# Will this change to a Trainium2 kernel pass its check?

The kernel runs 3 model parts in a row (pythia, gemma, granited) on the 8 cores of one Trainium2 chip. It is written with Tile and Bass and kept as a source tree under src/, which a build step joins into one file. The check builds it, runs it in the instruction-level simulator with the race detector on, and compares the outputs with a reference. The source before the change passes.

## The change

~~~diff
--- a/src/common/plan.py
+++ b/src/common/plan.py
@@ -19,24 +19,20 @@
     "gemma": {
         **stack(36864, w_qkv=18432, xT=18432, wo=9216, wr=9216, w0=24576, qkv=18432, mixT=16384, q=8192),
         **stack(184320, low=5920, att=12384),
-        **stack(0, hid3=18432, hid0=18432, hid2=18432, hid1=18432),
+        **stack(0, w_down=41472, hid=9216, part=9216, landing=18432, mine=4608),
         **stack(116736, h2=18432, w1=24576, w2=24576),
-        **stack(190240, x1T=4096, mlp=8288, tok=928, first=2176, xs=2304, x1=2656),
-        **stack(135168, down1=8064),
-        **stack(159744, out=18432),
-        **stack(82944, mine=5632),
+        **stack(190240, mlp=6752, x1T=4096),
+        **stack(202624, tok=928, first=2176, xs=2304, x1=2656),
     },
     "granited": {
-        **stack(0, gu01=16384, xm=2048, q0=12288, act=6144, gu00=16384, small=2048, o0=8192, q1=8192, gain=2048),
-        **stack(73728, gu10=16384, gu11=16384, d00=8192, d01=8192, d10=8192, d11=8192, recv2=3968),
-        **stack(143232, k0=8192, v1=8192),
-        **stack(159744, k1=8192, o1=8192),
-        **stack(178176, recv=6144, const=18304, kv1=4096),
-        **stack(159744, rows=4096),
-        **stack(63488, v0=8192),
-        **stack(130656, kv0=4096),
-        **stack(156192, xt=1024),
-        **stack(184320, gain_rows=4096),
+        **stack(92160, s0=8192, s1=8192, kv_raw=4096, kv=4096),
+        **stack(135168, s3=8192, s4=8192, s5=8192),
+        **stack(116736, s6=8192, s7=8192, small=2048),
+        **stack(0, s8=8192, s9=8192, s10=8192, s11=8192, s12=8192, s13=8192, s14=8192, s15=8192, s16=8192, s17=8192),
+        **stack(82944, recv2=3968, gain_rows=4096),
+        **stack(86912, rows=4096),
+        **stack(159744, const=18304, recv=6144),
+        **stack(184320, act=6144, xm=2048, gain=2048, xt=1024),
     },
 }
 LIVE = (
@@ -46,13 +42,13 @@
     "pythia: sum y recv spare land res late, gemma: w_qkv first xT wo wr w0 qkv att xs",
     "pythia: y, gemma: w_qkv first xT wo wr w0 qkv mixT q low att xs",
     "gemma: wo wr w0 h2 mixT low x1T mlp tok first xs x1 w2",
-    "gemma: hid3 hid0 hid2 hid1 wo wr w0 h2 w1 w2 low x1T mlp tok first xs x1, shared: shared",
-    "gemma: hid1 hid2 hid3 wo w0 down1 out mine tok first xs x1, granited: q0 k0 const",
-    "gemma: hid2 hid3 wo w0 down1 out mine tok first xs x1, granited: q0 k0 o0 v0 const",
-    "gemma: hid3 wo w0 down1 out mine tok first xs x1, granited: q0 k0 o0 v0 gu00 xt act small gain kv0 const recv",
-    "gemma: out mine tok first xs x1, granited: q0 k0 o0 v0 gu00 gu01 xm recv2 xt act small gain kv0 const recv",
-    "granited: gu01 xm q0 act gu00 small o0 q1 gain gu10 gu11 d00 d01 d10 d11 recv2 k0 v1 k1 o1 kv1 const recv,"
-    "shared: shared",
+    "gemma: w_down hid wr w0 h2 w1 w2 low x1T mlp tok first xs x1, shared: shared",
+    "gemma: w_down hid wr h2 w1 w2 low x1T mlp tok first xs x1, granited: s0 s1 kv_raw, shared: shared",
+    "gemma: w_down hid wr h2 w2 low x1T mlp tok first xs x1, granited: s0 s1 kv_raw s3 s4 s5, shared: shared",
+    "gemma: w_down hid part landing mine x1T tok first xs x1, granited: s0 s1 kv_raw kv s3 s4 s5 s6 s7 small recv2"
+    " gain_rows const recv act xm gain xt, shared: shared",
+    "granited: s0 s1 kv_raw kv s3 s4 s5 s6 s7 small s8 s9 s10 s11 s12 s13 s14 s15 s16 s17 recv2 rows const recv act"
+    " xm gain, shared: shared",
 )
 BANKS = {
     "pythia": {
@@ -63,7 +59,8 @@
     "gemma": {
         "xT": (0, 1, 6), "k": (2,), "v": (3,), "rot": (7,), "q": (4, 5), "scores": (6,), "probs": (1,), "mix": (7,),
         "gain": (7, 2), "warm": (4, 5, 5, 5), "row": (1,), "y": (2, 3), "mean_y": (0,), "mean_x": (6,), "x1T": (0, 7),
-        "r2": (6,), "unit": (4, 5, 2, 3), "unit_relay": (2, 3, 4, 5, 0, 1), "down": (6, 7), "mean_z": (0,),
+        "r2": (6,), "unit": (4, 5, 2, 3), "unit_relay": (2, 3, 4, 5, 0, 1),
+        "down": (5, 0), "row_z": (1,), "mean_z": (1,),
     },
     "granited": {"s": (6,), "kt": (5, 0), "mm": (1, 2, 3), "small": (4,)},
 }
--- a/src/gemma/config.py
+++ b/src/gemma/config.py
@@ -8,6 +8,8 @@
 FF = 9216
 FC = FF // N_CORES
 NG = 3
+NF = 3 * NG
+CW = 384
 EPS = 1e-6
 ROOT_D = 1.0 / 48.0
 CAP = 50.0
@@ -22,7 +24,7 @@
         "g_m": (ALL,),
         "w_gate": (None, ALL),
         "w_up": (None, ALL),
-        "w_down": (None, ALL),
+        "w_down": (ALL, None),
         "g_m2": (ALL,),
     }
 
--- a/src/gemma/down.py
+++ b/src/gemma/down.py
@@ -1,44 +1,62 @@
-from src.common.base import F32, P
+from functools import partial
+from src.common.base import ALU, F32, P
 from src.common.exchange import open_block, row_halves
 from src.common.handover import store
 from src.common.matmul import accumulate
+from src.common.order import Weave
 from src.common.vector import add_scaled, times
-from src.gemma.config import COLS, D, NG, NT
+from src.gemma.config import COLS, CW, D, NF, NT
 from src.gemma.consts import row_gain
 from src.gemma.oproj import my_share, scale, share
 from src.gemma.plan import allocate_down
-ORDER = [(r, g, j) for some in (range(6), (6, 7)) for g in range(NG) for r in some for j in range(3)]
-def product(k, t):
-    z = k.bank("down", [P, COLS])
-    accumulate(k.nc, z[:], [(k.hid[t, g][:, r, j, :], k.w_down[9 * r + 3 * g + j]) for r, g, j in ORDER])
-    my_share(k, t, "z", z[:])
-    k.last_part = times(k.nc, k.zg[t % 2][:], z[:], k.g_m2[:])
+CHUNKS = D // CW
+def product(k, t, c):
+    part, cols = k.part[t % 2], slice(CW * c, CW * c + CW)
+    if c == 0:
+        k.ex_out.release(part)
+    z, w, at = k.bank("down", [P, CW]), k.w_down[c // 2], slice(CW * (c % 2), CW * (c % 2) + CW)
+    accumulate(k.nc, z[:], [(k.hid[t, f // 3][:, f % 3, :], w[:, f, at]) for f in range(NF)])
+    k.nc.scalar.copy(part[:, cols], z[:])
+    if c == CHUNKS - 1:
+        k.ex_out.broadcast(k.landing[t][:], part[:], rearrange="R p (S f) -> S p R f", sizes=dict(f=COLS))
+def collect(k, t):
+    got, two = k.landing[t], k.sum2
+    add = lambda out, a, b: k.nc.vector.tensor_tensor(out=out, in0=a, in1=b, op=ALU.add)
+    add(two[:], got[:, 0:2], got[:, 2:4])
+    for r in (4, 6):
+        add(two[:], two[:], got[:, r : r + 2])
+    z = two[:, 0]
+    add(z, z, two[:, 1])
+    my_share(k, t, "z", z)
+    times(k.nc, k.zg[t % 2][:], z, k.g_m2[:])
+    share(k, t, "z")
 def finish(k, t):
     add_scaled(k.nc, k.out_mine[t][:], k.zg[t % 2][:], scale(k, t, "z"), k.x1[:, t, :])
-    rows = k.out_rows[t]
+    rows = k.landing[t]
     if t:
         k.ex_out.root(rows, k.out_mine[t][:], lambda rank: rows[:, rank, :])
     else:
         k.ex_out.all_gather(row_halves(lambda rank, part: rows[part, rank, :], k.out_mine[t]), rows, 32)
 def store_tile(k, t):
-    store(k, k.nc.sync, slice(P * t, P * t + P), slice(0, D), k.out_rows[t][:].rearrange("p r c -> p (r c)"))
+    store(k, k.nc.sync, slice(P * t, P * t + P), slice(0, D), k.landing[t][:].rearrange("p r c -> p (r c)"))
 def next_rows(k):
-    return k.out_rows[0][0:32].rearrange("p r c -> p (r c)")[:, 0:2048]
-def down(k):
+    return k.landing[0][0:32].rearrange("p r c -> p (r c)")[:, 0:2048]
+def down(k, behind_products):
     allocate_down(k)
-    k.map.free("xs")
-    k.g_m2 = row_gain(k, k.map.tile("xs", "g_m2", [P, COLS], F32), 1)
-    k.ex_out = open_block(k, "gemma_out", [k.rows["z"], *k.out_rows], 2 * NT, 6)
-    for t in range(NT):
-        product(k, t)
-        share(k, t, "z")
-        if t:
-            finish(k, t - 1)
-        else:
-            k.ex_hid.settle()
-        yield
-def finish_last(k):
-    finish(k, NT - 1)
-    for t in range(2, NT):
-        store_tile(k, t)
+    k.g_m2 = row_gain(k, k.map.tile("x1T", "g_m2", [P, COLS], F32), 1)
+    k.ex_out = open_block(k, "gemma_out", [k.rows["z"], *k.landing], 3 * NT, 6)
+    behind = {2: collect, 4: finish}
+    def piece(t, c):
+        product(k, t, c)
+        if t and c in behind:
+            behind[c](k, t - 1)
+        if t > 1 and c == 1:
+            store_tile(k, t - 2)
+        if (t, c) == (NT - 1, CHUNKS - 1):
+            behind_products()
+    def end():
+        finish(k, NT - 1)
+        store_tile(k, NT - 2)
+    pieces = [partial(piece, t, c) for t in range(NT) for c in range(CHUNKS)]
+    return Weave([*pieces, partial(collect, k, NT - 1), end, partial(store_tile, k, NT - 1)])
 
--- a/src/gemma/gate_up.py
+++ b/src/gemma/gate_up.py
@@ -4,13 +4,12 @@
 from src.common.vector import gelu, times
 from src.gemma.config import NT
 NAMES = ("w_gate", "w_up")
-BUFFERS = 5
 class Unit:
     def __init__(self, k, g, t, n, use):
         self.k, self.g, self.t, self.b = k, g, t, k.gu[n % 2]
         self.ps = {name: k.bank(use, [P, 3, P]) for name in NAMES}
         self.r2 = k.r2[:, t : t + 1, :].to_broadcast([P, 3, P])
-        self.h = k.hid_mine[n % BUFFERS]
+        self.h = k.hid[t, g]
     def matmuls(self, name, j):
         k, g, t = self.k, self.g, self.t
         main, rest, f = k.w_all[name, g][:, :, P * j : P * j + P], k.w_rest[name], P * (3 * g + j)
@@ -57,19 +56,10 @@
         relay.wait("dve", gelu)
         relay.wait("dve", up)
         relay.finished(relay.signal("dve", unit.product()), [unit.b["gelu"], unit.b["up"], unit.h])
-def send_hidden(k, g, t, n):
-    k.ex_hid.everyone(k.hid[t, g][:], k.hid_mine[n % BUFFERS][:], "R p j q -> S p R j q")
-def later_groups(k):
+def later_groups(k, behind_group):
     k.gu_relay = Relay(k, "gate_up", ("pe", "dve", "act"))
-    k.loads.advance()
-    n = NT
     for g in (1, 2):
         for t in range(NT):
-            if n >= BUFFERS:
-                k.ex_hid.release(k.hid_mine[n % BUFFERS])
-            gate_up_relay(k, g, t, n)
-            send_hidden(k, g, t, n)
-            n += 1
-        if g == 1:
-            k.loads.advance()
+            gate_up_relay(k, g, t, NT * g + t)
+        behind_group()
 
--- a/src/gemma/loads.py
+++ b/src/gemma/loads.py
@@ -1,7 +1,7 @@
 from functools import partial
 from src.common.base import N_CORES, P
 from src.common.stream import Batches, Load, in_steps, whole
-from src.gemma.config import COLS
+from src.gemma.config import COLS, CW, NF
 def projections(k):
     rows = lambda name: k.ins[name].rearrange("(p k) c -> p k c", p=P)
     k_and_v = [in_steps(k.wk, rows("w_k"), 6), in_steps(k.wv, rows("w_v"), 6)]
@@ -33,20 +33,15 @@
     src = k.ins[name].rearrange("(R q) c -> R q c", q=COLS)[:, 0:256, cols].rearrange("R (p j) c -> p R j c", j=2)
     pieces = [(r, j) for r in range(0, N_CORES, step) for j in range(2)]
     return [Load([w], [(dst[:, r : r + step, j, :], src[:, r : r + step, j, :]) for r, j in pieces])]
-def down(k, region, count):
-    k.map.free(region)
-    rows, loads = k.ins["w_down"].rearrange("(n i p) c -> n p i c", p=P, i=2), []
-    for _ in range(count):
-        n = len(k.w_down) // 2
-        w = k.map.tile(region, f"w_down{n}", [P, 2, COLS])
-        k.w_down += [w[:, 0, :], w[:, 1, :]]
-        loads.append(whole(w, rows[n]))
-    return loads
+def down(k, n):
+    w = k.map.tile("w_down", f"w_down{n}", [P, NF, 2 * CW])
+    k.w_down.append(w)
+    return [in_steps(w, k.ins["w_down"].rearrange("(f p) c -> p f c", p=P)[:, :, 2 * CW * n : 2 * CW * (n + 1)], 3)]
 def batches(k):
     gate_up = lambda g, step: [partial(main_rows, k, name, g, step) for name in ("w_gate", "w_up")]
     first = [partial(projections, k), partial(small_gains, k)]
     units = [partial(tables, k), partial(output_weights, k), partial(rest, k, "w_gate"), partial(rest, k, "w_up")]
     units += [*gate_up(0, 2), *gate_up(1, 8), *gate_up(2, 8)]
-    units += [partial(down, k, *place) for place in (("wo", 8), ("w0", 21), ("down1", 7))]
-    return Batches(k.stream, "gemma", first + units, (2, 5, 1, 2, 3, 1, 1))
+    units += [partial(down, k, n) for n in range(3)]
+    return Batches(k.stream, "gemma", first + units, (2, 5, 1, 2, 5))
 
--- a/src/gemma/middle.py
+++ b/src/gemma/middle.py
@@ -3,7 +3,7 @@
 from src.common.order import run
 from src.gemma.config import NT
 from src.gemma.consts import column_gains, row_gain, warm
-from src.gemma.gate_up import gate_up, send_hidden
+from src.gemma.gate_up import gate_up
 from src.gemma.oproj import mlp_input, mlp_scale, output_projection, residual, share
 from src.gemma.plan import allocate_hidden, allocate_mlp
 def output_projections(k, a3):
@@ -40,7 +40,7 @@
     residual(k, 2)
     share(k, 1, "x")
 def first_group(k):
-    allocate_hidden(k, range(3))
+    allocate_hidden(k)
     s0, s1, s2, s3 = (mlp_scale(k, t) for t in range(NT))
     u0, u1, u2 = (gate_up(k, 0, t, t) for t in range(3))
     run(u0, 1)
@@ -62,25 +62,17 @@
     run(u1)
     run(u2, 3)
     run(s2, 1)
-    allocate_hidden(k, (3,))
     for block in (k.ex_kv, k.ex_mix, k.ex_h):
         block.settle()
-    k.map.free("x1T")
-    k.hid_mine += k.map.tiles("x1T", "hid_mine_", 2, [P, 3, P])
     u3 = gate_up(k, 0, 3, 3)
-    k.ex_hid = open_block(k, "gemma_hid", list(k.hid.values()), 12, 5)
     k.map.free("w2")
     k.loads.advance()
-    send_hidden(k, 0, 0, 0)
-    send_hidden(k, 0, 1, 1)
     run(u3, 1)
     run(s2)
     run(u2)
-    send_hidden(k, 0, 2, 2)
     run(u3, 1)
     run(s3, 1)
     run(u3, 1)
     run(s3)
     run(u3)
-    send_hidden(k, 0, 3, 3)
 
--- a/src/gemma/oproj.py
+++ b/src/gemma/oproj.py
@@ -9,7 +9,7 @@
     square_sum(k.nc, values, k.junk[:, 0 : values.shape[1]], ROOT_D, k.tok[t]["mine"][:, i : i + 1])
 def share(k, t, n):
     nc, i = k.nc, MEANS.index(n)
-    ps = k.bank("row", [1, P])
+    ps = k.bank("row_z" if n == "z" else "row", [1, P])
     nc.tensor.matmul(ps[:], k.tok[t]["mine"][:, i : i + 1], k.consts.ident32[:], start=True, stop=True)
     row = k.row[n][32 * t : 32 * t + 1, :]
     k.last_row = nc.scalar.copy(row, ps[:])
--- a/src/gemma/plan.py
+++ b/src/gemma/plan.py
@@ -69,18 +69,19 @@
     k.r2 = m.tile("mlp", "r2", [P, NT, P], F32)
     k.diag = m.tile("low", "diag", [P, P], F32)
     gate = m.tile("mlp", "gate", [P, 3, P], F32)
-    gelu, up = m.tiles("mlp", "gelu", 2, [P, 3, P]), m.tiles("mlp", "up", 1, [P, 3, P])
-    up.append(m.tile("low", "up1", [P, 3, P]))
+    gelu, up = m.tiles("mlp", "gelu", 2, [P, 3, P]), m.tiles("mlp", "up", 2, [P, 3, P])
     k.gu = [{"gate": gate, "gelu": gelu[i], "up": up[i]} for i in range(2)]
-    k.hid_mine = m.tiles("mlp", "hid_mine", 3, [P, 3, P])
-def allocate_hidden(k, tiles):
-    for t in tiles:
+def allocate_hidden(k):
+    for t in range(NT):
         for g in range(NG):
-            k.hid[t, g] = k.map.tile(f"hid{t}", f"hid{t}{g}", [P, N_CORES, 3, P])
+            k.hid[t, g] = k.map.tile("hid", f"hid{t}{g}", [P, 3, P])
 def allocate_down(k):
     m = k.map
-    k.out_rows = m.tiles("out", "out_rows", NT, [P, N_CORES, COLS])
+    m.free("x1T", "xs")
+    k.part = m.tiles("part", "part", 2, [P, D])
+    k.landing = m.tiles("landing", "landing", NT, [P, N_CORES, COLS])
     k.out_mine = m.tiles("mine", "out_mine", NT, [P, COLS])
     k.zg = m.tiles("mine", "zg", 2, [P, COLS], F32)
-    k.row["z"], k.rows["z"] = m.tile("mine", "row_z", [P, P], F32), m.tile("mine", "rows_z", [P, P], F32)
+    k.sum2 = m.tile("xs", "sum2", [P, 2, COLS], F32)
+    k.row["z"], k.rows["z"] = m.tile("x1T", "row_z", [P, P], F32), m.tile("x1T", "rows_z", [P, P], F32)
 
--- a/src/granited/attention.py
+++ b/src/granited/attention.py
@@ -34,17 +34,18 @@
                 out = ps[32 * j : 32 * j + 32, c, 0:129]
                 blockwise(k.nc, out, qx[rows, lo : lo + 32], kt[rows, b, 0:129], i == 0, i == 7)
     return ps
-def projections(k, l, xt, gain, wkv, beside_norm):
+def projections(k, l, xt, gain, wkv):
     v, s, c = k.nc.vector, k.nc.scalar, k.const
     g = gram(k, xt)
     xg, parts = scaled_input(k, xt, gain, g, BATCH)
-    wkv = beside_norm() or wkv
+    k.beside.run(1)
     (wq,) = of(k, l, "wq")
     ps, ms = qkv_matmuls(k, xg, wq, wkv, lambda: mean_square(k, parts, c["ones"][:]))
     r = rstd(k, ms)
     qkv = act(k, "qkv", [128, 3, BATCH])
     s.copy(qkv[:], ps[:])
     s.preload_act_table(ACTF.Exp)
+    k.beside.run(1)
     rot, rot_k = rotate(k, qkv)
     if l == 0:
         k.loads.advance(k.last_rotated)
@@ -85,17 +86,18 @@
                     first, last = (cc, h, i) == (0, 0, 0), (cc, h, i) == (1, 1, 3)
                     blockwise(k.nc, mix[32 * j : 32 * j + 32, :], probs, values, first, last)
     return mix
-def attention(k, l, xt, gain, wkv, beside_norm=lambda: None, beside_scores=lambda: None):
+def attention(k, l, xt, gain, wkv):
     v, s, t = k.nc.vector, k.nc.scalar, k.nc.tensor
-    qkv, r = projections(k, l, xt, gain, wkv, beside_norm)
+    qkv, r = projections(k, l, xt, gain, wkv)
+    k.beside.run(1)
     s_ps = scores(k)
-    beside_scores()
     vx = new_values(k, qkv, r)
     bias, sums, pn, tot, rinv, pr = (small(k, name, 1) for name in ("bias", "sums", "pn", "tot", "rinv", "pr"))
     row_shift(k.nc, bias[:], s_ps[:, :, 0:129])
     p = act(k, "p", [128, 2, 128])
     exp_rows(k.nc, p[:], s_ps[:, :, 0:128], bias[:], total=sums[:])
     exp_rows(k.nc, pn[:], s_ps[:, 0, 128:129], bias[:])
+    k.beside.run(1)
     spread_probs(k, p)
     v.tensor_add(tot[:], sums[:], pn[:])
     v.reciprocal(rinv[:], tot[:])
@@ -114,5 +116,6 @@
     k.loads.advance(gate)
     mg = k.recv["mg", l % 2]
     k.ex.all_gather(lambda rank: [(mg[64 * g0 : 64 * g0 + 64, rank, :], send[:, g0, :]) for g0 in range(2)], mg, 32)
+    k.beside.run(2)
     return mg
 
--- a/src/granited/keys.py
+++ b/src/granited/keys.py
@@ -24,7 +24,7 @@
     bank_pipeline(k.keys_relay, "key_blocks", steps, banks, [kc, ident])
 def join_kv(k, layer):
     wk, wv = of(k, layer, "wk", "wv")
-    t = k.map.turn("kv1" if layer else "kv0", "wkv", [128, KCH, 2 * E], n=1)
+    t = k.map.turn("kv", "wkv", [128, KCH, 2 * E], n=1)
     k.nc.scalar.copy(t[:, :, 0:E], wk[:])
     k.nc.gpsimd.tensor_copy(t[:, :, E:], wv[:])
     return t
--- a/src/granited/layers.py
+++ b/src/granited/layers.py
@@ -13,22 +13,21 @@
     build_early(k)
     build_patterns(k)
     zero_backgrounds(k)
-def take_input(k, x):
+def prepare(k):
+    k.ex = open_block(k, "granited", list(k.recv.values()), 4 * LAYERS - 1, 2)
+    key_blocks(k, 0, BLOCKS)
+    k.loads.advance()
+    k.gains = transpose_rows(k, k.gain_rows[:], "const", "gains")
+def prepare_norm(k):
+    build_rotations(k)
+    build_late(k)
+    k.gain_a, k.wkv = gain_tile(k, "g_a", 0), join_kv(k, 0)
+def first_attention(k, x):
     own_columns(k, k.own[:], x, OWN)
-    k.gains = transpose_rows(k, k.gain_rows[:], "const", "gains")
+    k.nc.scalar.preload_act_table(ACTF.Sqrt)
     k.xt = transpose_rows(k, x, "xt", "xt_in")
-    k.gain_a = gain_tile(k, "g_a", 0)
-def first_attention(k, beside_scores):
-    k.ex = open_block(k, "granited", list(k.recv.values()), 4 * LAYERS - 1, 2)
-    k.nc.scalar.preload_act_table(ACTF.Sqrt)
-    def beside_norm():
-        key_blocks(k, 0, BLOCKS)
-        wkv = join_kv(k, 0)
-        build_rotations(k)
-        return wkv
-    mg = attention(k, 0, k.xt, k.gain_a, None, beside_norm, beside_scores)
+    mg = attention(k, 0, k.xt, k.gain_a, k.wkv)
     k.xr = transpose_own(k)
-    build_late(k)
     return mg
 def layer(k, l):
     gain = gain_tile(k, "g_a", l)
--- a/src/granited/loads.py
+++ b/src/granited/loads.py
@@ -2,9 +2,11 @@
 from src.common.stream import Batches, Load, whole
 from src.granited.config import E, HID, KCH, LAYERS, OWN
 from src.granited.plan import place
-PLAN = (3, 2, 2, 2, 3, 2, 3, 3, 3, 2, 3, 3, 2)
+PLAN = (3, 3, 2, 1, 1, 1, 1, 0, 8, 3, 3, 2, 2, 3)
 def tile(k, name, layer, shape):
-    out = k.streamed[name, layer] = k.map.turn(place(name, layer), name, [128] + shape, n=1)
+    region = place(name, layer)
+    k.map.free(region)
+    out = k.streamed[name, layer] = k.map.tile(region, f"{name}_{layer}", [128] + shape)
     return out
 def of(k, layer, *names):
     return [k.streamed[name, layer] for name in names]
@@ -13,7 +15,9 @@
 def wq(k, l):
     return [whole(tile(k, "wq", l, [KCH, 256]), rows(k, "w_q", l))]
 def wkv(k, l):
-    return [whole(tile(k, name, l, [KCH, E]), rows(k, "w_" + name[1], l)) for name in ("wk", "wv")]
+    for name in ("wk", "wv"):
+        k.streamed[name, l] = k.map.turn("kv_raw", name, [128, KCH, E], n=1)
+    return [whole(k.streamed[name, l], rows(k, "w_" + name[1], l)) for name in ("wk", "wv")]
 def kc(k, l):
     src = k.ins["k_past"][l].rearrange("b o (q s) e -> (b o q) s e", q=4)
     out = tile(k, "kc", l, [64 * E])
--- a/src/granited/mlp.py
+++ b/src/granited/mlp.py
@@ -31,6 +31,7 @@
     s.preload_act_table(ACTF.Sqrt)
     hid = act(k, "hid", [128, 128])
     v.scalar_tensor_tensor(out=hid[:], in0=th[:], scalar=1.0, in1=zu[:], op0=ALU.add, op1=ALU.mult)
+    k.beside.run(1)
     ht = k.bank("mm", [128, 128], BF16)
     gate = t.transpose(ht[:], hid[:], k.consts.ident[:])
     k.loads.advance(gate)
@@ -40,6 +41,7 @@
     at = lambda rank, row: 32 * (rank % 4) + row // 4
     place = lambda rank, rows: hg[at(rank, rows.start) : at(rank, rows.stop), rank // 4, :]
     k.ex.all_gather(row_halves(place, send), hg, 32)
+    k.beside.run(2)
     return hg
 def down(k, l, hg):
     ps = k.bank("mm", [128, 2, BATCH])
--- a/src/granited/plan.py
+++ b/src/granited/plan.py
@@ -1,16 +1,22 @@
 from src.common.arena import Map
 from src.common.base import F32
 from src.common.layer import Layer
+from src.common.order import Weave
 from src.granited.config import BATCH, D, KCH, KT_PITCH, LAYERS, OWN
+UNITS = ("kc", "wq", "vc", "wo", "wgu0", "wgu1", "wgu2", "wgu3", "wd0", "wd1")
+SLOTS = (
+    (0, 1, 3, 4, 5, 6, 7, 0, 1, 3),
+    (4, 8, 9, 10, 11, 12, 13, 5, 6, 7),
+    (0, 1, 3, 14, 15, 16, 17, 4, 8, 9),
+)
 def place(name, layer):
-    n = layer % 2
-    fixed = {"wk": "q0", "wv": "q0", "vc": "v1" if layer else "v0"}
-    two = {"wq": "q%d", "kc": "k%d", "wo": "o%d", "wd0": "d%d0", "wd1": "d%d1"}
-    two.update({"wgu0": "gu%d0", "wgu1": "gu%d0", "wgu2": "gu%d1", "wgu3": "gu%d1"})
-    return fixed[name] if name in fixed else two[name] % n
+    return f"s{SLOTS[layer][UNITS.index(name)]}"
 def begin(program, ins, out):
     k = Layer(program, Map(program.arena, "granited"), ins, out)
-    m, c, k.streamed = k.map, {}, {}
+    k.const, k.recv, k.streamed, k.beside = {}, {}, {}, Weave()
+    return k
+def allocate(k):
+    m, c = k.map, k.const
     k.gain_rows = m.tile("gain_rows", "gain_rows", [2 * LAYERS, D])
     for name, shape in (
         ("kt", [BATCH, KT_PITCH]), ("angles", [2, 32]), ("mask", [BATCH]), ("ones", [128]),
@@ -22,13 +28,10 @@
     c["wide"], c["one"] = m.tile("const", "wide", [1, 2, 4, 32]), m.tile("const", "one", [1, 1])
     c["cs"] = m.tile("const", "cos_sin", [128, 2], F32)
     k.own = m.tile("const", "x_own", [BATCH, OWN])
-    k.const = c
-    k.recv = {}
     for name, region, shape in (
         ("mg", "recv", [8, 2 * BATCH]), ("xm", "xm", [KCH, BATCH]), ("hg", "recv", [2, KCH * BATCH]),
         ("xa", "recv2", [KCH, BATCH]),
     ):
         for l in range(2):
             k.recv[name, l] = m.tile(region, f"{name}_{l}", [128] + shape)
-    return k
 
--- a/src/granited/residual.py
+++ b/src/granited/residual.py
@@ -28,6 +28,7 @@
     k.ex.all_gather(row_halves(place, send), dst, 32)
     new = k.map.turn("recv2", "xr", [128, 2, BATCH], F32)
     add_scaled(k.nc, new[:], ps[:], 0.5, xr[:])
+    k.beside.run(2)
     return new
 def open_output(k):
     k.out_rows = k.map.tile("rows", "out_rows", [BATCH, D])
--- a/src/schedule.py
+++ b/src/schedule.py
@@ -2,7 +2,7 @@
 from src.common.relay import Relay
 from src.gemma import loads as gemma_loads
 from src.gemma import plan as gemma_plan
-from src.gemma.down import down, finish_last, next_rows, store_tile
+from src.gemma.down import CHUNKS, down, next_rows
 from src.gemma.gate_up import later_groups
 from src.gemma.heads import attention, first_pair, first_tile, k_and_v, open_kv, second_pair
 from src.gemma.middle import first_group, output_projections
@@ -10,7 +10,7 @@
 from src.granited import plan as granited_plan
 from src.granited.config import LAYERS
 from src.granited.consts import load_small
-from src.granited.layers import behind_attention, constants, first_attention, layer, take_input
+from src.granited.layers import behind_attention, constants, first_attention, layer, prepare, prepare_norm
 from src.pythia import loads as pythia_loads
 from src.pythia import plan as pythia_plan
 from src.pythia.down import down as pythia_down
@@ -52,24 +52,22 @@
 def gemma_to_granited(program, g, ins, out):
     k = granited_plan.begin(program, ins, out)
     k.loads, k.keys_relay = granited_loads.batches(k), Relay(k, "keys", ("pe", "dve", "act"))
+    k.loads.advance()
+    later_groups(g, k.loads.advance)
+    granited_plan.allocate(k)
     load_small(k)
-    later_groups(g)
-    tiles = down(g)
-    run(tiles, 1)
-    k.loads.advance(g.last_part)
+    work = down(g, k.loads.advance)
     constants(k)
-    run(tiles, 1)
-    k.loads.advance(g.last_part)
-    store_tile(g, 0)
-    run(tiles, 1)
-    k.loads.advance(g.last_part)
-    store_tile(g, 1)
-    run(tiles)
-    k.loads.advance(g.last_part)
-    take_input(k, next_rows(g))
-    mix = first_attention(k, lambda: finish_last(g))
+    work.run(CHUNKS)
+    prepare(k)
+    work.run(3)
+    prepare_norm(k)
+    work.run(4)
+    k.beside = work
+    mix = first_attention(k, next_rows(g))
+    behind_attention(k, 0, mix)
+    work.run()
     g.ex_out.settle()
-    behind_attention(k, 0, mix)
     return k
 def schedule(program, ins, outs):
     p = pythia_stages(program, ins["pythia"], outs[0])
~~~

## Review

The diff moves part of the gemma down products beside granited layer 0 and re-plans the memory, starting with src/common/plan.py. First question: how are stack offsets, LIVE rows and the banks defined in src/common/plan.py before the change, and what does the file check about overlap?

~~~text
$ cat -n src/common/plan.py | sed -n '1,80p'
1	SBUF_BYTES = 212480
2	ALIGN = 32
3	def stack(at, **sizes):
4	    out = {}
5	    for name, size in sizes.items():
6	        assert size % ALIGN == 0, (name, size)
7	        out[name] = (at, size)
8	        at += size
9	    assert at <= SBUF_BYTES, (out, at)
10	    return out
11	REGIONS = {
12	    "shared": stack(210688, shared=1792),
13	    "pythia": {
14	        **stack(0, wup=51200, hmT=20480, head=89600),
15	        **stack(161280, att=28960, hid=10240, mix=3072, early=4480, late=2656),
16	        **stack(0, sum=16384, y=20480),
17	        **stack(55296, part=16384, dn=66560, recv=20480, spare=2560, land=19456, res=9504),
18	    },
19	    "gemma": {
20	        **stack(36864, w_qkv=18432, xT=18432, wo=9216, wr=9216, w0=24576, qkv=18432, mixT=16384, q=8192),
21	        **stack(184320, low=5920, att=12384),
22	        **stack(0, hid3=18432, hid0=18432, hid2=18432, hid1=18432),
23	        **stack(116736, h2=18432, w1=24576, w2=24576),
24	        **stack(190240, x1T=4096, mlp=8288, tok=928, first=2176, xs=2304, x1=2656),
25	        **stack(135168, down1=8064),
26	        **stack(159744, out=18432),
27	        **stack(82944, mine=5632),
28	    },
29	    "granited": {
30	        **stack(0, gu01=16384, xm=2048, q0=12288, act=6144, gu00=16384, small=2048, o0=8192, q1=8192, gain=2048),
31	        **stack(73728, gu10=16384, gu11=16384, d00=8192, d01=8192, d10=8192, d11=8192, recv2=3968),
32	        **stack(143232, k0=8192, v1=8192),
33	        **stack(159744, k1=8192, o1=8192),
34	        **stack(178176, recv=6144, const=18304, kv1=4096),
35	        **stack(159744, rows=4096),
36	        **stack(63488, v0=8192),
37	        **stack(130656, kv0=4096),
38	        **stack(156192, xt=1024),
39	        **stack(184320, gain_rows=4096),
40	    },
41	}
42	LIVE = (
43	    "pythia: wup hmT head att hid mix early late",
44	    "pythia: wup hmT dn att hid mix early late",
45	    "pythia: sum y part dn recv spare land res hid mix late, gemma: w_qkv first",
46	    "pythia: sum y recv spare land res late, gemma: w_qkv first xT wo wr w0 qkv att xs",
47	    "pythia: y, gemma: w_qkv first xT wo wr w0 qkv mixT q low att xs",
48	    "gemma: wo wr w0 h2 mixT low x1T mlp tok first xs x1 w2",
49	    "gemma: hid3 hid0 hid2 hid1 wo wr w0 h2 w1 w2 low x1T mlp tok first xs x1, shared: shared",
50	    "gemma: hid1 hid2 hid3 wo w0 down1 out mine tok first xs x1, granited: q0 k0 const",
51	    "gemma: hid2 hid3 wo w0 down1 out mine tok first xs x1, granited: q0 k0 o0 v0 const",
52	    "gemma: hid3 wo w0 down1 out mine tok first xs x1, granited: q0 k0 o0 v0 gu00 xt act small gain kv0 const recv",
53	    "gemma: out mine tok first xs x1, granited: q0 k0 o0 v0 gu00 gu01 xm recv2 xt act small gain kv0 const recv",
54	    "granited: gu01 xm q0 act gu00 small o0 q1 gain gu10 gu11 d00 d01 d10 d11 recv2 k0 v1 k1 o1 kv1 const recv,"
55	    "shared: shared",
56	)
57	BANKS = {
58	    "pythia": {
59	        "warm": (3,), "ga": (6,), "rot": (2,), "norm": (4, 5, 6, 7), "norm3": (6, 7, 6), "qkv": (0, 1, 2, 3, 4, 5),
60	        "qkt": (0, 1, 5, 6), "scores": (2,), "probs": (3,), "values": (7,), "mix": (6,), "bup": (6,),
61	        "up": (4, 5, 0, 1), "down": (0, 1, 2, 3), "sums": (4, 5),
62	    },
63	    "gemma": {
64	        "xT": (0, 1, 6), "k": (2,), "v": (3,), "rot": (7,), "q": (4, 5), "scores": (6,), "probs": (1,), "mix": (7,),
65	        "gain": (7, 2), "warm": (4, 5, 5, 5), "row": (1,), "y": (2, 3), "mean_y": (0,), "mean_x": (6,), "x1T": (0, 7),
66	        "r2": (6,), "unit": (4, 5, 2, 3), "unit_relay": (2, 3, 4, 5, 0, 1), "down": (6, 7), "mean_z": (0,),
67	    },
68	    "granited": {"s": (6,), "kt": (5, 0), "mm": (1, 2, 3), "small": (4,)},
69	}
70	def check():
71	    for line in LIVE:
72	        used = []
73	        for part in line.split(","):
74	            layer, names = part.strip().split(":")
75	            used += [(*REGIONS[layer][name], f"{layer} {name}") for name in names.split()]
76	        used.sort()
77	        for (a, size, one), (b, _, other) in zip(used, used[1:]):
78	            assert a + size <= b, f"{one} overlaps {other}: {line}"
~~~

plan.py lines 3-78 showed that regions are fixed byte ranges and that LIVE only checks listed names, so real release is elsewhere. The new act at 184320 overlaps low at 184320 and mlp at 190240. Question: where are Map, Weave, open_block, release and settle defined, and who uses them?

~~~text
$ grep -rnE 'class |def (open_block|release|settle|root|everyone|broadcast|all_gather|transpose_rows|own_columns|bank|turn|free|advance|run)\b' src/common
src/common/handover.py:5:def own_columns(k, dst, rows, width):
src/common/reduce.py:2:class ColumnSums:
src/common/reduce.py:24:class TokenSums:
src/common/layer.py:5:class Program:
src/common/layer.py:14:class Layer:
src/common/arena.py:11:class Arena:
src/common/arena.py:15:    def bank(self, n, shape, dtype=F32, name="ps"):
src/common/arena.py:18:class Map:
src/common/arena.py:34:    def turn(self, region, name, shape, dtype=BF16, n=2):
src/common/arena.py:42:    def free(self, *regions):
src/common/arena.py:47:    def bank(self, use, shape, dtype=F32):
src/common/stream.py:4:class Load(NamedTuple):
src/common/stream.py:12:class Stream:
src/common/stream.py:35:class Batches:
src/common/stream.py:39:    def advance(self, after=None):
src/common/relay.py:2:class Relay:
src/common/order.py:7:def run(steps, count=None):
src/common/order.py:15:class Weave:
src/common/order.py:20:    def run(self, n=None):
src/common/consts.py:3:class Constants:
src/common/exchange.py:5:class Exchange:
src/common/exchange.py:8:def open_block(k, name, outs, arrivals, lanes, pile=False):
src/common/exchange.py:12:class Block:
src/common/exchange.py:28:    def turn(self):
src/common/exchange.py:44:    def settle(self, keep=0):
src/common/exchange.py:47:    def release(self, tile):
src/common/exchange.py:55:    def broadcast(self, dst, src, to=None, **pattern):
src/common/exchange.py:63:    def everyone(self, dst, src, pattern):
src/common/exchange.py:84:    def root(self, dst, src, slot):
src/common/exchange.py:90:    def all_gather(self, halves, landing, packets):
~~~

The grep located exchange.py, arena.py, order.py and stream.py as owners of the used calls. The diff opens gemma_out with 3 * NT = 12 arrivals and 6 lanes while granited opens its own block with 2 lanes. Question: how does exchange.py count arrivals, and what does release(part) wait for before part is overwritten?

~~~text
$ cat -n src/common/exchange.py | sed -n '1,80p'
1	import concourse.bass as bass
2	from src.common.base import GROUP, N_CORES
3	from src.common.routes import BY_XOR, TO_ROOT, arms, engines, route
4	RING = 59
5	class Exchange:
6	    def __init__(self, tc):
7	        self.tc, self.blocks = tc, []
8	def open_block(k, name, outs, arrivals, lanes, pile=False):
9	    blocks = k.exchange.blocks
10	    blocks.append(Block(k.exchange.tc, name, outs, arrivals, lanes, pile, first=not blocks))
11	    return blocks[-1]
12	class Block:
13	    def __init__(self, tc, name, outs, arrivals, lanes, pile, first):
14	        self.tc, self.pile = tc, pile
15	        n = RING if first else arrivals + lanes
16	        self.block = tc.collective(replica_groups=GROUP, shared_outs=[o[:] for o in outs], sems=n, stream=name)
17	        self.cc = self.block.__enter__()
18	        slots = list(self.cc.sems)[n - arrivals - lanes :]
19	        self.arrivals, self.lanes = slots[:arrivals], slots[arrivals:]
20	        self.unread = []
21	        self.expected = {}
22	    def arrival(self):
23	        sem = self.arrivals.pop(0)
24	        self.expected[id(sem)] = 0
25	        return sem
26	    def landed(self, sem, acquire):
27	        return self.cc.wait_inc(sem, self.expected.pop(id(sem)), acquire=[a[:] for a in acquire])
28	    def turn(self):
29	        self.lanes.append(self.lanes.pop(0))
30	    def _lane(self):
31	        lane = self.lanes[0]
32	        if not self.pile:
33	            self.turn()
34	            while any(u[0] is lane for u in self.unread):
35	                self.settle_oldest()
36	        return lane
37	    def settle_oldest(self):
38	        lane = self.unread[0][0]
39	        mine = [u for u in self.unread if u[0] is lane]
40	        self.unread = [u for u in self.unread if u[0] is not lane]
41	        count = sum(u[1] for u in mine)
42	        sources = [source for u in mine for source in u[2]]
43	        self.cc.wait_inc(lane, count, acquire_for_writing=sources, block_collective=True)
44	    def settle(self, keep=0):
45	        while len(self.unread) > keep:
46	            self.settle_oldest()
47	    def release(self, tile):
48	        while any(source.tensor.name == tile[:].tensor.name for u in self.unread for source in u[2]):
49	            self.settle_oldest()
50	    def _sent(self, lane, count, sources):
51	        if self.block is not None:
52	            self.block.__exit__(None, None, None)
53	            self.block = None
54	        self.unread.append((lane, count, sources))
55	    def broadcast(self, dst, src, to=None, **pattern):
56	        arrived, lane = to or self.arrivals.pop(0), self._lane()
57	        inc = self.cc.remote_dma_broadcast_einops(dst, src, remote_sem=arrived, local_sem=lane, **pattern)
58	        self._sent(lane, self.tc.nc.gpsimd.remote_dma_broadcast_local_sem_inc, [src])
59	        if to is None:
60	            self.cc.wait_inc(arrived, inc, acquire=[dst])
61	        else:
62	            self.expected[id(to)] += inc
63	    def everyone(self, dst, src, pattern):
64	        self.broadcast(dst, src, repeat=pattern)
65	    def direct(self, sends, landing, packets=None):
66	        arrived, lane = self.arrivals.pop(0), self._lane()
67	        due, sent = [], set()
68	        for rank, chip in arms(self.tc):
69	            due = due or arriving(sends, chip)
70	            mine = [(route(chip[rank], chip[to], mask), chip[to], dst, src) for to, mask, dst, src in sends(rank, chip)]
71	            self.cc.remote_dma_fused([transfer(*one, arrived, packets) for one in mine], local_sem=lane)
72	            sent.add(sum(engines(mask) for mask, *_ in mine))
73	            if len(set(due)) > 1 and due[rank]:
74	                self.cc.wait_inc(arrived, due[rank], acquire=[landing[:]])
75	        (count,) = sent
76	        self._sent(lane, count, [src for *_, src in mine])
77	        if len(set(due)) == 1:
78	            self.cc.wait_inc(arrived, due[0], acquire=[landing[:]])
79	    def to_mate(self, dst, src, landing):
80	        self.direct(lambda rank, chip: [(rank ^ 1, None, dst(rank), src(rank))], landing)
~~~

The grep also placed Map.turn, Map.free and Map.bank at arena.py lines 18-47. From the diff's changed tile and free calls: what happens when a tile is placed on bytes that overlap another live region, for instance act over low and mlp?

~~~text
$ cat -n src/common/arena.py | sed -n '1,60p'
1	from src.common.base import BF16, BYTES, F32
2	from src.common.plan import ALIGN, BANKS, REGIONS, check
3	BANK_BYTES = 2048
4	def tile_bytes(shape, dtype):
5	    size = BYTES[dtype]
6	    for n in shape[1:]:
7	        size *= n
8	    return (size + ALIGN - 1) // ALIGN * ALIGN
9	def by_slice(steps, tiles):
10	    return [(tile, i) for (a, b), tile in zip(steps, tiles) for i in range(b - a)]
11	class Arena:
12	    def __init__(self, sbuf, psum):
13	        check()
14	        self.sbuf, self.psum, self.made = sbuf, psum, 0
15	    def bank(self, n, shape, dtype=F32, name="ps"):
16	        self.made += 1
17	        return self.psum.tile(list(shape), dtype, name=f"{name}_{self.made}", offset=n * BANK_BYTES)
18	class Map:
19	    def __init__(self, arena, layer):
20	        self.arena, self.regions, self.banks = arena, REGIONS[layer], BANKS.get(layer, {})
21	        self.used, self.turns = dict.fromkeys(self.regions, 0), {}
22	        self.calls = dict.fromkeys(self.banks, 0)
23	    def _reserve(self, region, name, size):
24	        start, room = self.regions[region]
25	        at = self.used[region]
26	        assert at + size <= room, (region, name, at, size, room)
27	        self.used[region] = at + size
28	        return start + at
29	    def tile(self, region, name, shape, dtype=BF16):
30	        at = self._reserve(region, name, tile_bytes(shape, dtype))
31	        return self.arena.sbuf.tile(list(shape), dtype, name=name, offset=at)
32	    def tiles(self, region, name, n, shape, dtype=BF16):
33	        return [self.tile(region, f"{name}{i}", shape, dtype) for i in range(n)]
34	    def turn(self, region, name, shape, dtype=BF16, n=2):
35	        size = tile_bytes(shape, dtype)
36	        if (region, name) not in self.turns:
37	            self.turns[region, name] = [self._reserve(region, name, n * size), size, 0]
38	        at, room, count = ring = self.turns[region, name]
39	        assert size <= room, (region, name, size, room)
40	        ring[2] += 1
41	        return self.arena.sbuf.tile(list(shape), dtype, name=name, offset=at + count % n * room)
42	    def free(self, *regions):
43	        for region in regions:
44	            self.used[region] = 0
45	            for key in [k for k in self.turns if k[0] == region]:
46	                del self.turns[key]
47	    def bank(self, use, shape, dtype=F32):
48	        banks = self.banks[use]
49	        n = banks[self.calls[use] % len(banks)]
50	        self.calls[use] += 1
51	        return self.arena.bank(n, shape, dtype, use)
~~~

exchange.py showed release(part) settles lanes, oldest first, until no unread send has that tile as its source, and that broadcast without to makes later accesses to its destination wait for the arrival. arena.py showed placement by fixed offset, banks included. Hazards: row_z and mean_z share bank 1 with mm, down shares 5 and 0 with kt; landing is written twice; early s slots lie on the bytes of gemma's w0, w1 and h2. Question: which banks live across the new beside.run points in attention.py?

~~~text
$ cat -n src/granited/attention.py | sed -n '1,80p'
1	from src.common.base import ACTF, ALU, BF16, F32
2	from src.common.matmul import accumulate, blockwise
3	from src.common.order import apart
4	from src.common.softmax import exp_rows, row_shift
5	from src.common.vector import add_scaled
6	from src.granited.config import BATCH, E, GRP, KCH
7	from src.granited.loads import of
8	from src.granited.norm import gram, mean_square, rstd, scaled_input, small
9	def act(k, name, shape, dtype=BF16):
10	    return k.map.turn("act", name, shape, dtype, n=1)
11	def qkv_matmuls(k, xg, wq, wkv, between):
12	    ps = k.bank("mm", [128, 3, BATCH])
13	    for c in range(KCH):
14	        for j in range(2):
15	            w = wq[:, c, 128 * j : 128 * j + 128]
16	            blockwise(k.nc, ps[:, j, :], w, xg[:, c, :], c == 0 and j == 0, c == KCH - 1)
17	    mid = between()
18	    accumulate(k.nc, ps[:, 2, :], [(wkv[:, c, :], xg[:, c, :]) for c in range(KCH)], first=False, skip_group_check=True)
19	    return ps, mid
20	def rotate(k, qkv):
21	    ps = k.bank("mm", [128, GRP, BATCH])
22	    ps_k = k.bank("small", [128, BATCH])
23	    for g in range(GRP):
24	        blockwise(k.nc, ps[:, g, :], k.const[f"rot_q{g % 2}"][:], qkv[:, g // 2, :], g == 0, True)
25	    k.last_rotated = accumulate(k.nc, ps_k[:], [(k.const["rot_k"][:], qkv[:, 2, :])])
26	    return ps, ps_k
27	def scores(k):
28	    qx, kt, ps = k.const["qx"], k.const["kt"], k.bank("s", [128, 2, 512])
29	    for i in range(8):
30	        for j in range(4):
31	            for c in range(2):
32	                b, rows = 8 * j + i, slice(64 * c, 64 * c + 64)
33	                lo = 32 * b - 4 * i
34	                out = ps[32 * j : 32 * j + 32, c, 0:129]
35	                blockwise(k.nc, out, qx[rows, lo : lo + 32], kt[rows, b, 0:129], i == 0, i == 7)
36	    return ps
37	def projections(k, l, xt, gain, wkv, beside_norm):
38	    v, s, c = k.nc.vector, k.nc.scalar, k.const
39	    g = gram(k, xt)
40	    xg, parts = scaled_input(k, xt, gain, g, BATCH)
41	    wkv = beside_norm() or wkv
42	    (wq,) = of(k, l, "wq")
43	    ps, ms = qkv_matmuls(k, xg, wq, wkv, lambda: mean_square(k, parts, c["ones"][:]))
44	    r = rstd(k, ms)
45	    qkv = act(k, "qkv", [128, 3, BATCH])
46	    s.copy(qkv[:], ps[:])
47	    s.preload_act_table(ACTF.Exp)
48	    rot, rot_k = rotate(k, qkv)
49	    if l == 0:
50	        k.loads.advance(k.last_rotated)
51	    v.tensor_mul(
52	        c["qx"][:, 0 : 32 * BATCH].rearrange("p (b f) -> p b f", f=32)[:, :, 0:GRP],
53	        rot[:].rearrange("p g b -> p b g"), r[:].unsqueeze(2).to_broadcast([128, BATCH, GRP]),
54	    )
55	    v.tensor_mul(c["kt"][:, :, 128:129], rot_k[:].unsqueeze(2), r[:].unsqueeze(2))
56	    return qkv, r
57	def new_values(k, qkv, r):
58	    vrep = act(k, "vrep", [128, BATCH, GRP])
59	    spread = lambda t: t.unsqueeze(2).to_broadcast([64, BATCH, GRP])
60	    k.nc.gpsimd.tensor_mul(vrep[64:128], spread(qkv[64:128, 2, :]), spread(r[64:128, :]))
61	    vx = k.bank("small", [128, E], BF16)
62	    k.nc.tensor.transpose(vx[:], vrep[64:128].rearrange("p b g -> p (b g)"), k.consts.ident[64:128, 64:128])
63	    return vx
64	def spread_probs(k, p):
65	    v, s, t, ident, ptx = k.nc.vector, k.nc.scalar, k.nc.tensor, k.consts.ident, k.const["ptx"]
66	    blocks = ptx[:, :, 0 : 16 * 32].rearrange("p a (b f) -> p a b f", f=32)
67	    for cc in range(2):
68	        pt = k.bank("mm", [128, 2, 128], BF16)
69	        for h in range(2):
70	            for b2 in range(2):
71	                t.transpose(pt[64 * b2 : 64 * b2 + 64, h, :], p[:, cc, 64 * h : 64 * h + 64], ident[:])
72	        src = pt[:].rearrange("p h (b x g) -> p h b x g", x=2, g=GRP)
73	        even = v.tensor_copy(blocks[0:64, 2 * cc : 2 * cc + 2, :, 0:4], src[0:64, :, :, 0])
74	        odd = s.copy(blocks[64:128, 2 * cc : 2 * cc + 2, :, 4:8], src[64:128, :, :, 1])
75	        apart(k.tc, odd, even, "one PSUM bank, but different quadrants")
76	def value_matmuls(k, vc):
77	    ptx, mix = k.const["ptx"], k.bank("mm", [128, E])
78	    for cc in range(2):
79	        for h in range(2):
80	            for i in range(4):
~~~

attention.py lines 37-80 showed ps copied out at line 46 before the second new run point, rot and rot_k read by lines 51-55, and vx in bank small. r and qkv stay live past the run points into lines 57-63. Question, from its import of gram and small: where do norm.py's tiles and banks lie?

~~~text
$ cat -n src/granited/norm.py | sed -n '1,50p'
1	from src.common.base import ALU, BF16, F32
2	from src.common.matmul import accumulate, blockwise
3	from src.common.norms import rstd_sqrt
4	from src.granited.config import BATCH, D, EPS, KCH
5	def small(k, name, cols, dtype=F32):
6	    return k.map.turn("small", f"{name}{cols}", [128, cols], dtype)
7	def gram(k, xt):
8	    g = k.bank("small", [128, BATCH])
9	    for c in range(KCH):
10	        q = c % 4
11	        blockwise(k.nc, g[32 * q : 32 * q + 32, :], xt[:, c, :], xt[:, c, :], c < 4, c >= KCH - 4)
12	    return g
13	def scaled_input(k, xt, gain, g, cols):
14	    v = k.nc.vector
15	    xg = k.map.turn("act", "xg", [128, KCH, BATCH], n=1)
16	    h = KCH // 2
17	    v.tensor_mul(xg[:, :h, :], xt[:, :h, :], gain[:, :h, :])
18	    full = small(k, "diag", BATCH)
19	    if cols == 1:
20	        row = small(k, "dsum", 1)
21	        v.scalar_tensor_tensor(
22	            out=full[:], in0=g[:], scalar=1.0 / D, in1=k.const["mask"][:], op0=ALU.mult, op1=ALU.mult, accum_out=row[:]
23	        )
24	        full = row
25	    else:
26	        v.tensor_mul(full[:], g[:], k.const["mask"][:])
27	    v.tensor_mul(xg[:, h:, :], xt[:, h:, :], gain[:, h:, :])
28	    hi, lo = small(k, "hi", cols, BF16), small(k, "lo", cols, BF16)
29	    v.tensor_copy(hi[:], full[:])
30	    v.tensor_sub(lo[:], full[:], hi[:])
31	    return xg, (hi, lo)
32	def mean_square(k, parts, spread):
33	    ms = k.bank("small", [128, parts[0].shape[1]])
34	    accumulate(k.nc, ms[:], [(spread, part[:]) for part in parts])
35	    return ms
36	def rstd(k, ms):
37	    root, r = small(k, "root", ms.shape[1]), small(k, "rstd", ms.shape[1])
38	    rstd_sqrt(k, r[:], root[:], ms[:], EPS)
39	    return r
~~~

With the layout of norm.py asked for, the remaining part of attention decides the later run points. Question: which banks and tiles do attention.py lines 80-118 hold when the diff's run(1) after exp_rows and run(2) after all_gather execute?

~~~text
$ cat -n src/granited/attention.py | sed -n '76,118p'
76	def value_matmuls(k, vc):
77	    ptx, mix = k.const["ptx"], k.bank("mm", [128, E])
78	    for cc in range(2):
79	        for h in range(2):
80	            for i in range(4):
81	                for j in range(4):
82	                    b1, c4 = 4 * j + i, 2 * h + cc
83	                    lo = 32 * b1 - 8 * i
84	                    probs, values = ptx[:, 2 * cc + h, lo : lo + 32], vc[:, b1, E * c4 : E * c4 + E]
85	                    first, last = (cc, h, i) == (0, 0, 0), (cc, h, i) == (1, 1, 3)
86	                    blockwise(k.nc, mix[32 * j : 32 * j + 32, :], probs, values, first, last)
87	    return mix
88	def attention(k, l, xt, gain, wkv, beside_norm=lambda: None, beside_scores=lambda: None):
89	    v, s, t = k.nc.vector, k.nc.scalar, k.nc.tensor
90	    qkv, r = projections(k, l, xt, gain, wkv, beside_norm)
91	    s_ps = scores(k)
92	    beside_scores()
93	    vx = new_values(k, qkv, r)
94	    bias, sums, pn, tot, rinv, pr = (small(k, name, 1) for name in ("bias", "sums", "pn", "tot", "rinv", "pr"))
95	    row_shift(k.nc, bias[:], s_ps[:, :, 0:129])
96	    p = act(k, "p", [128, 2, 128])
97	    exp_rows(k.nc, p[:], s_ps[:, :, 0:128], bias[:], total=sums[:])
98	    exp_rows(k.nc, pn[:], s_ps[:, 0, 128:129], bias[:])
99	    spread_probs(k, p)
100	    v.tensor_add(tot[:], sums[:], pn[:])
101	    v.reciprocal(rinv[:], tot[:])
102	    v.tensor_mul(pr[:], pn[:], rinv[:])
103	    vxp = act(k, "vxp", [128, E], F32)
104	    v.tensor_scalar(out=vxp[:], in0=vx[:], scalar1=pr[:], scalar2=None, op0=ALU.mult)
105	    s.preload_act_table(ACTF.Sqrt)
106	    mix = value_matmuls(k, *of(k, l, "vc"))
107	    mixn = act(k, "mixn", [128, E])
108	    add_scaled(k.nc, mixn[:], mix[:], rinv[:], vxp[:])
109	    mt = k.bank("mm", [64, 128], BF16)
110	    gate = t.transpose(mt[:], mixn[:], k.consts.ident[:])
111	    send = k.map.turn("act", "mix_send", [64, 2, 2 * BATCH])
112	    by_group = mt[:].rearrange("p (b g1 g0) -> p g0 g1 b", g1=2, g0=2)
113	    v.tensor_copy(send[:].rearrange("p g0 (g1 b) -> p g0 g1 b", g1=2), by_group)
114	    k.loads.advance(gate)
115	    mg = k.recv["mg", l % 2]
116	    k.ex.all_gather(lambda rank: [(mg[64 * g0 : 64 * g0 + 64, rank, :], send[:, g0, :]) for g0 in range(2)], mg, 32)
117	    return mg
~~~

The diff rewrites PLAN in src/granited/loads.py and place in src/granited/plan.py, and slots s15 to s17 (57344-81920) reach from the end of part over landing into mine. Question: which units does each batch of PLAN allocate, and in what order, in src/granited/loads.py?

~~~text
$ cat -n src/granited/loads.py | sed -n '1,60p'
1	from functools import partial
2	from src.common.stream import Batches, Load, whole
3	from src.granited.config import E, HID, KCH, LAYERS, OWN
4	from src.granited.plan import place
5	PLAN = (3, 2, 2, 2, 3, 2, 3, 3, 3, 2, 3, 3, 2)
6	def tile(k, name, layer, shape):
7	    out = k.streamed[name, layer] = k.map.turn(place(name, layer), name, [128] + shape, n=1)
8	    return out
9	def of(k, layer, *names):
10	    return [k.streamed[name, layer] for name in names]
11	def rows(k, name, l):
12	    return k.ins[name][l].rearrange("(p c) n -> p c n", c=KCH)
13	def wq(k, l):
14	    return [whole(tile(k, "wq", l, [KCH, 256]), rows(k, "w_q", l))]
15	def wkv(k, l):
16	    return [whole(tile(k, name, l, [KCH, E]), rows(k, "w_" + name[1], l)) for name in ("wk", "wv")]
17	def kc(k, l):
18	    src = k.ins["k_past"][l].rearrange("b o (q s) e -> (b o q) s e", q=4)
19	    out = tile(k, "kc", l, [64 * E])
20	    return [Load([out], [(out[:].rearrange("p (s e) -> p s e", e=E), src)])]
21	def vc(k, l):
22	    src = k.ins["v_past"][l].rearrange("(b1 b2) o (p c) e -> (b2 o p) b1 (c e)", b2=2, c=4)
23	    return [whole(tile(k, "vc", l, [16, 4 * E]), src)]
24	def wo(k, l):
25	    return [whole(tile(k, "wo", l, [KCH, OWN]), k.ins["w_o"][l].rearrange("(c p) n -> p c n", p=128))]
26	def wgu(k, l, quarter):
27	    out, chunks = tile(k, f"wgu{quarter}", l, [2, 4, HID]), slice(4 * quarter, 4 * quarter + 4)
28	    return [Load([out], [(out[:, i], rows(k, name, l)[:, chunks, :]) for i, name in enumerate(("w_gate", "w_up"))])]
29	def wd(k, l, a):
30	    src = k.ins["w_down"][l].rearrange("(a p c) n -> a p c n", a=2, c=KCH)
31	    return [whole(tile(k, f"wd{a}", l, [KCH, OWN]), src[a])]
32	def batches(k):
33	    units = [partial(kc, k, 0)]
34	    for l in range(LAYERS):
35	        units += [partial(load, k, l) for load in (wq, wkv, vc, wo)]
36	        units += [partial(wgu, k, l, quarter) for quarter in range(4)]
37	        units += [partial(wd, k, l, a) for a in range(2)]
38	        units += [partial(kc, k, l + 1)] * (l + 1 < LAYERS)
39	    return Batches(k.stream, "granited", units, PLAN)
~~~

loads.py lines 32-39 give units kc0, wq0, wkv0, and so on, so PLAN's 14 batches put 8 units at the ninth advance: six in s8 to s13, over w_down and part of hid, one in s5, and wkv1 in kv_raw. norm.py takes its banks from small, the tiles of its helper small from region small, and xg from region act. Question: which lines of src/granited call advance, beside or bank, in which functions?

~~~text
$ grep -rnE '^def |    def |advance\(|beside|bank\(|small\(|own_columns|gpsimd|last_' src/granited
src/granited/layers.py:3:from src.common.handover import own_columns
src/granited/layers.py:12:def constants(k):
src/granited/layers.py:16:def take_input(k, x):
src/granited/layers.py:17:    own_columns(k, k.own[:], x, OWN)
src/granited/layers.py:21:def first_attention(k, beside_scores):
src/granited/layers.py:24:    def beside_norm():
src/granited/layers.py:29:    mg = attention(k, 0, k.xt, k.gain_a, None, beside_norm, beside_scores)
src/granited/layers.py:33:def layer(k, l):
src/granited/layers.py:37:def behind_attention(k, l, mg):
src/granited/norm.py:5:def small(k, name, cols, dtype=F32):
src/granited/norm.py:7:def gram(k, xt):
src/granited/norm.py:8:    g = k.bank("small", [128, BATCH])
src/granited/norm.py:13:def scaled_input(k, xt, gain, g, cols):
src/granited/norm.py:18:    full = small(k, "diag", BATCH)
src/granited/norm.py:20:        row = small(k, "dsum", 1)
src/granited/norm.py:28:    hi, lo = small(k, "hi", cols, BF16), small(k, "lo", cols, BF16)
src/granited/norm.py:32:def mean_square(k, parts, spread):
src/granited/norm.py:33:    ms = k.bank("small", [128, parts[0].shape[1]])
src/granited/norm.py:36:def rstd(k, ms):
src/granited/norm.py:37:    root, r = small(k, "root", ms.shape[1]), small(k, "rstd", ms.shape[1])
src/granited/config.py:12:def input_shard_spec() -> dict[str, tuple]:
src/granited/mlp.py:8:def gate_up(k, xg, wgu, between):
src/granited/mlp.py:9:    ps = k.bank("mm", [128, 2, 128])
src/granited/mlp.py:17:def mlp(k, l, xt, gain):
src/granited/mlp.py:25:    hr = small(k, "hr", 1)
src/granited/mlp.py:34:    ht = k.bank("mm", [128, 128], BF16)
src/granited/mlp.py:36:    k.loads.advance(gate)
src/granited/mlp.py:44:def down(k, l, hg):
src/granited/mlp.py:45:    ps = k.bank("mm", [128, 2, BATCH])
src/granited/mlp.py:52:        k.loads.advance(last)
src/granited/consts.py:5:def load_small(k):
src/granited/consts.py:8:        k.stream.beside(k.nc.scalar, angles[0:1, i, :], k.ins[name][:, :])
src/granited/consts.py:10:        k.stream.beside(k.nc.scalar, k.gain_rows[LAYERS * i : LAYERS * (i + 1)], k.ins[name][:, :])
src/granited/consts.py:11:def build_early(k):
src/granited/consts.py:17:def zero_backgrounds(k):
src/granited/consts.py:20:def build_patterns(k):
src/granited/consts.py:29:def build_rotations(k):
src/granited/consts.py:34:    turn = k.bank("small", [128, 2])
src/granited/consts.py:47:def build_late(k):
src/granited/consts.py:49:def transpose_rows(k, rows, region, name):
(96 lines in all)
~~~

The diff's LIVE row with act omits low and mlp, so the late gemma readers of those regions matter, as does the placement of junk, tok, rows and r2. Question: in which regions does gemma's plan place the tiles that my_share, share, scale and finish use?

~~~text
$ cat -n src/gemma/plan.py | sed -n '12,86p'
12	    k.junk = m.tile("first", "junk", [P, COLS])
13	    k.sx, k.sx_eps, k.ra = (m.tile("first", name, [P, NT], F32) for name in ("sx", "sx_eps", "ra"))
14	    k.ga = m.tile("first", "ga", [P, KD], F32)
15	    k.xs = m.tile("xs", "xs", [P, NT, COLS])
16	    k.wq = m.tile("w_qkv", "wq", [P, KD, HD])
17	    k.wk = m.tile("w_qkv", "wk", [P, KD, P])
18	    k.wv = m.tile("w_qkv", "wv", [P, KD, P])
19	    k.wo = m.tile("wo", "wo", [P, 16, COLS])
20	    k.w_rest = {name: m.tile("wr", f"{name}_rest", [P, 2, k.ins[name].shape[1]]) for name in ("w_gate", "w_up")}
21	    k.w_all = {(name, 0): m.tile("w0", f"{name}0", [P, 16, 384]) for name in ("w_gate", "w_up")}
22	    return k
23	def allocate_attention(k):
24	    m = k.map
25	    k.xT = m.tiles("xT", "xT", 2, [P, KD, 256])
26	    k.k_raw = m.tiles("qkv", "k_raw", 2, [P, 2, 256])
27	    k.v = m.tiles("qkv", "v", 2, [P, 2, 2, P])
28	    k.kT = m.tiles("qkv", "kT", 2, [P, 2, 256])
29	    k.rot_raw = m.tile("qkv", "rot_raw", [P, 2, NT, P])
30	    k.cs = m.tile("qkv", "cs", [P, 3, T])
31	    k.rot = m.tile("qkv", "rot", [P, 2, NT, P])
32	    k.tmp_k = m.tiles("qkv", "tmp_k", 2, [P, 2, 256])
33	    k.tmp_q = m.tiles("qkv", "tmp_q", 2, [P, 2, P])
34	    k.q_raw = m.tiles("qkv", "q_raw", 2, [P, 2, P])
35	    k.k_mine = m.tiles("q", "k_mine", 2, [P, 256])
36	    k.v_mine = m.tiles("q", "v_mine", 2, [P, 2, P])
37	    k.qT = m.tiles("q", "qT", NT, [P, 2, P])
38	    k.mix = m.tiles("q", "mix", NT, [P, 2, P])
39	    k.mixT = m.tiles("mixT", "mixT", NT, [P, N_CORES, 2, P])
40	    k.junk_x = m.tile("att", "junk_x", [P, D])
41	    k.mask = m.tile("low", "mask", [P, 3, P])
42	    k.att = [
43	        {
44	            "th": m.tile("att", f"th{i}", [P, 384], F32),
45	            "p": m.tile("att", f"p{i}", [P, 384]),
46	            "pT": m.tile("att", f"pT{i}", [P, 384]),
47	            "st": m.tile("low", f"st{i}", [P, 8], F32),
48	        }
49	        for i in range(2)
50	    ]
51	    k.row = {n: m.tile("low", f"row_{n}", [P, P], F32) for n in "yx"}
52	    k.rows = {n: m.tile("low", f"rows_{n}", [P, P], F32) for n in "yx"}
53	    k.zeros = m.tile("low", "zeros", [P, 256])
54	def allocate_mlp(k):
55	    m = k.map
56	    k.g_a2 = m.tile("low", "g_a2", [P, COLS], F32)
57	    k.yg = m.tiles("w2", "yg", NT, [P, COLS], F32)
58	    k.h_main = m.tiles("h2", "h_main", NT, [P, 16, P])
59	    k.h_rest = m.tiles("h2", "h_rest", NT, [P, 2, P])
60	    k.tok = [
61	        {
62	            "mine": m.tile("tok", f"mine{t}", [P, 8], F32),
63	            "r": m.tile("tok", f"r{t}", [P, 8], F32),
64	        }
65	        for t in range(NT)
66	    ]
67	    k.x1 = m.tile("x1", "x1", [P, NT, COLS])
68	    k.x1T = [(m.tile("x1T", f"x1T{t}", [P, 2, P]), m.tile("x1T", f"x1r{t}", [16, 2, P])) for t in range(NT)]
69	    k.r2 = m.tile("mlp", "r2", [P, NT, P], F32)
70	    k.diag = m.tile("low", "diag", [P, P], F32)
71	    gate = m.tile("mlp", "gate", [P, 3, P], F32)
72	    gelu, up = m.tiles("mlp", "gelu", 2, [P, 3, P]), m.tiles("mlp", "up", 1, [P, 3, P])
73	    up.append(m.tile("low", "up1", [P, 3, P]))
74	    k.gu = [{"gate": gate, "gelu": gelu[i], "up": up[i]} for i in range(2)]
75	    k.hid_mine = m.tiles("mlp", "hid_mine", 3, [P, 3, P])
76	def allocate_hidden(k, tiles):
77	    for t in tiles:
78	        for g in range(NG):
79	            k.hid[t, g] = k.map.tile(f"hid{t}", f"hid{t}{g}", [P, N_CORES, 3, P])
80	def allocate_down(k):
81	    m = k.map
82	    k.out_rows = m.tiles("out", "out_rows", NT, [P, N_CORES, COLS])
83	    k.out_mine = m.tiles("mine", "out_mine", NT, [P, COLS])
84	    k.zg = m.tiles("mine", "zg", 2, [P, COLS], F32)
85	    k.row["z"], k.rows["z"] = m.tile("mine", "row_z", [P, P], F32), m.tile("mine", "rows_z", [P, P], F32)
~~~

The grep showed granited calls of advance at mlp.py lines 36 and 52; gemma/plan.py showed low and mlp unused by z tiles. By PLAN sums 3,6,8,9,10,11,12,12,20,23,26,28,30,33, layer 2's wgu3 (unit 30) falls in batch 14. Question: does mlp.py need wgu3 before the fourteenth advance, and which banks live at its run points?

~~~text
$ cat -n src/granited/mlp.py | sed -n '1,60p'
1	from src.common.base import ACTF, ALU, BF16, F32
2	from src.common.exchange import row_halves
3	from src.common.matmul import blockwise
4	from src.granited.attention import act
5	from src.granited.config import BATCH, KCH, LAYERS
6	from src.granited.loads import of
7	from src.granited.norm import gram, mean_square, rstd, scaled_input, small
8	def gate_up(k, xg, wgu, between):
9	    ps = k.bank("mm", [128, 2, 128])
10	    for c in range(KCH):
11	        for q in range(4):
12	            w = wgu[c // 4][:, :, c % 4, q::4]
13	            blockwise(k.nc, ps[32 * q : 32 * q + 32], xg[:, c, :], w, c == 0, c == KCH - 1)
14	        if c == 7:
15	            mid = between()
16	    return ps, mid
17	def mlp(k, l, xt, gain):
18	    v, s, t = k.nc.vector, k.nc.scalar, k.nc.tensor
19	    g = gram(k, xt)
20	    xg, parts = scaled_input(k, xt, gain, g, 1)
21	    spread = k.const["rep_m"][:].rearrange("p q b -> p (q b)")
22	    gu, ms = gate_up(k, xg, of(k, l, "wgu0", "wgu1", "wgu2", "wgu3"), lambda: mean_square(k, parts, spread))
23	    r = rstd(k, ms)
24	    s.preload_act_table(ACTF.Tanh)
25	    hr = small(k, "hr", 1)
26	    v.tensor_scalar_mul(hr[:], r[:], 0.5)
27	    hz, th, zu = (act(k, name, [128, 128], F32) for name in ("hz", "th", "zu"))
28	    v.tensor_scalar(out=hz[:], in0=gu[:, 0, :], scalar1=hr[:], scalar2=None, op0=ALU.mult)
29	    s.activation(th[:], hz[:], ACTF.Tanh)
30	    v.scalar_tensor_tensor(out=zu[:], in0=gu[:, 1, :], scalar=r[:], in1=hz[:], op0=ALU.mult, op1=ALU.mult)
31	    s.preload_act_table(ACTF.Sqrt)
32	    hid = act(k, "hid", [128, 128])
33	    v.scalar_tensor_tensor(out=hid[:], in0=th[:], scalar=1.0, in1=zu[:], op0=ALU.add, op1=ALU.mult)
34	    ht = k.bank("mm", [128, 128], BF16)
35	    gate = t.transpose(ht[:], hid[:], k.consts.ident[:])
36	    k.loads.advance(gate)
37	    send = k.map.turn("act", "h_send", [128, 128])
38	    v.tensor_copy(send[:], ht[:])
39	    hg = k.recv["hg", l % 2]
40	    at = lambda rank, row: 32 * (rank % 4) + row // 4
41	    place = lambda rank, rows: hg[at(rank, rows.start) : at(rank, rows.stop), rank // 4, :]
42	    k.ex.all_gather(row_halves(place, send), hg, 32)
43	    return hg
44	def down(k, l, hg):
45	    ps = k.bank("mm", [128, 2, BATCH])
46	    for a, wd in enumerate(of(k, l, "wd0", "wd1")):
47	        for ch in range(KCH):
48	            for part in range(2):
49	                w, x = wd[:, ch, part::2], hg[:, a, BATCH * ch : BATCH * ch + BATCH]
50	                last = blockwise(k.nc, ps[:, part, :], w, x, (a, ch, part) == (0, 0, 0), (a, ch) == (1, KCH - 1))
51	    if l + 1 < LAYERS:
52	        k.loads.advance(last)
53	    return ps
~~~

The same batch count rests on how Batches takes its plan, which no line has shown. Question: does advance in src/common/stream.py create one batch per call, does the constructor create any, and how does the gate instruction order a load?

~~~text
$ cat -n src/common/stream.py | sed -n '1,60p'
1	from typing import Any, NamedTuple
2	from src.common.order import after as order_after
3	SEMS = 24
4	class Load(NamedTuple):
5	    tiles: Any
6	    parts: Any
7	def whole(tile, source):
8	    return Load([tile], [(tile[:], source)])
9	def in_steps(tile, source, step):
10	    n = tile.shape[1]
11	    return Load([tile], [(tile[:, i : i + step], source[:, i : i + step]) for i in range(0, n, step)])
12	class Stream:
13	    def __init__(self, tc):
14	        self.tc, self.nc = tc, tc.nc
15	        self.sems = [tc.alloc_semaphore(f"load{i}") for i in range(SEMS)]
16	        self.at = 0
17	    def section(self, name, loads, after=None):
18	        done, issued, count = {}, [], [0] * SEMS
19	        for load in loads:
20	            for part in load.parts:
21	                n = self.at
22	                self.at = (n + 1) % SEMS
23	                count[n] += 16
24	                issued.append((self.sems[n], count[n], part))
25	                done.setdefault(issued[-1][:2], []).extend(tile[:] for tile in load.tiles)
26	        with self.tc.tile_critical(name=name, done=done) as section:
27	            if after is not None:
28	                order_after(self.tc, section, after, "a section of the stream", sync=True)
29	            for i, (sem, value, (dst, src)) in enumerate(issued):
30	                if i >= SEMS:
31	                    self.nc.sync.wait_ge(*issued[i - SEMS][:2])
32	                self.nc.sync.dma_start(out=dst, in_=src).then_inc(sem, 16)
33	    def beside(self, queue, dst, src):
34	        queue.dma_start(out=dst, in_=src)
35	class Batches:
36	    def __init__(self, stream, name, units, plan):
37	        self.stream, self.name, self.units = stream, name, list(units)
38	        self.plan, self.made = list(plan), 0
39	    def advance(self, after=None):
40	        n = self.plan.pop(0) if self.plan else 0
41	        loads = [load for unit in self.units[:n] for load in unit()]
42	        del self.units[:n]
43	        self.made += 1
44	        if loads:
45	            self.stream.section(f"{self.name}{self.made}", loads, after)
~~~

stream.py lines 39-45 create one batch per advance and none in the constructor; mlp.py line 22 reads wgu3 before the advance at line 36. The order of advances in src/granited/residual.py and keys.py was not shown, so the last batch stays open. Question: does the changed kernel pass the check?

## Verdict

1. The change splits w_down by rows: each core broadcasts partial products into landing, sums them, and runs part of these pieces beside granited layer 0. 2. Arrivals: 4 broadcasts, 4 z shares and 4 output sends likely make the 12 of 3 * NT. Each block has its own lanes, and exchange.py lines 47-49 settle part before reuse. 3. Landing is written twice. finish needs z shares from every core, which collect issues after reading landing, so the second write is likely ordered; scale was not read. 4. Banks: down uses 5 and 0, row_z and mean_z use 1. In attention.py lines 46-55 the mm tiles are consumed before the run points; vx and g lie in bank 4 (norm.py line 8), and mlp.py line 30 ends the use of gu. 5. act (184320 to 190464) covers low and the first bytes of mlp, whose tiles in gemma/plan.py are not named by the new down code; row_z and rows_z move to x1T, the new sum2 lies in xs, and zg stays in mine. 6. Slots: w_down ends at 41472 and s8 to s13 cover it from the ninth batch, which likely follows the last product. s0 follows key_blocks, s1 follows wq. 7. The heaviest open risk: layer 2's wgu3 is unit 30 in batch 14, while mlp.py line 22 needs it. With only the advances read it would be late; the slot plan (kc1 in wo's s4 at batch 7, nothing at 8, eight at 9) suggests one more advance per layer at the output projection, unread. Weighed as likely in time. 8. The kernel likely passes.

Forecast: passes.

## The check

~~~text
tile_stack_pythia_gemma_granited.py: 50 modules, 2472 lines
Relative error of output 0 in the simulator: 3.905e-03
Relative error of output 1 in the simulator: 6.818e-03
Relative error of output 2 in the simulator: 7.960e-03
1 passed
~~~

## What the pass rests on

The check passed, and the earlier question is open on one point: whether the output projection calls advance. Slots s8 to s13 over w_down are filled by the ninth advance. Question: which lines of src/granited/residual.py, keys.py and layers.py call advance or run the woven work?

~~~text
$ grep -rnE 'advance\(|beside\.run|^def (oproj|residual|output|layer|behind)' src/granited
src/granited/layers.py:19:    k.loads.advance()
src/granited/layers.py:32:def layer(k, l):
src/granited/layers.py:36:def behind_attention(k, l, mg):
src/granited/mlp.py:34:    k.beside.run(1)
src/granited/mlp.py:37:    k.loads.advance(gate)
src/granited/mlp.py:44:    k.beside.run(2)
src/granited/mlp.py:54:        k.loads.advance(last)
src/granited/attention.py:41:    k.beside.run(1)
src/granited/attention.py:48:    k.beside.run(1)
src/granited/attention.py:51:        k.loads.advance(k.last_rotated)
src/granited/attention.py:92:    k.beside.run(1)
src/granited/attention.py:100:    k.beside.run(1)
src/granited/attention.py:116:    k.loads.advance(gate)
src/granited/attention.py:119:    k.beside.run(2)
src/granited/residual.py:20:    k.loads.advance(last)
src/granited/residual.py:31:    k.beside.run(2)
~~~

With the advance list asked for, the other half is what Tile does when a new tile is placed on bytes whose old tile still has later readers. Question: which passages of the Tile docs speak of releasing a tile and of waiting for a slot?

~~~text
$ grep -rnE 'waiting for tile slot|deadlock|released|release of|last use|overlap' docs
(library or docs, not printed)
~~~

residual.py line 20 holds one more advance per layer, which closes the open point: the mlp gate at mlp.py line 37 is the eighth advance and behind_products the ninth. The Tile page, lines 48 to 50, speaks of tiles placed by offset. Question: what does Tile do when an old overlapped tile is read after the new tile's write?

~~~text
$ cat -n docs/trainium-docs/programming-models/02-tile.md | sed -n '46,52p'
(library or docs, not printed)
~~~

For tiles placed by offset, line 48 of the Tile page says that Tile holds back the first write of a tile until each tile that was written there before it is past its last use; the lines shown do not say if that last use may follow in program order. Question: which lines of lib/concourse print the text about tile slots and place a release against an allocation?

~~~text
$ grep -rnE 'tile slot|release_inst|last use|in program order|alloc_inst' lib/concourse/tile.py
(nothing)
~~~

lib/concourse/tile.py holds none of the searched texts, so those lines did not answer it. Question: which other files of lib/concourse speak of slots, of a conflicting tensor or of allocation order?

~~~text
$ grep -rnE '[Tt]ile slot|release_inst|alloc_inst|potentially conflicting|releases? .*(last|later)' lib/concourse
(library or docs, not printed)
~~~

The lib grep pointed to stub fields for allocation and release; it did not show which message the build prints. Question: does giving the eight units of batch 9 to batch 8, at the mlp gate of layer 0, fail as a deadlock of Tile's scheduler?

PLAN gives no unit to the eighth advance, the mlp gate of layer 0, and eight units to the ninth, which behind_products makes after the last gemma down product (3, 5). Six of those units lie in s8 to s13, bytes 0 to 49152, over w_down and part of hid; the other two lie in s5 and kv_raw. With the two counts exchanged the new tiles are placed before products (3, 4) and (3, 5), which still read w_down[2]. Their first write waits for a last use that follows in program order, so the scheduler likely deadlocks on tile slots.

~~~diff
--- a/src/granited/loads.py
+++ b/src/granited/loads.py
@@ -2,7 +2,7 @@
 from src.common.stream import Batches, Load, whole
 from src.granited.config import E, HID, KCH, LAYERS, OWN
 from src.granited.plan import place
-PLAN = (3, 3, 2, 1, 1, 1, 1, 0, 8, 3, 3, 2, 2, 3)
+PLAN = (3, 3, 2, 1, 1, 1, 1, 8, 0, 3, 3, 2, 2, 3)
 def tile(k, name, layer, shape):
     region = place(name, layer)
     k.map.free(region)
~~~

The build likely refuses the kernel with a deadlock on tile slots, since the loads of batch 8 wait for the last readers of w_down and hid, which come later in program order.

~~~text
tile_stack_pythia_gemma_granited.py: 50 modules, 2472 lines
Relative error of output 0 in the simulator: 3.905e-03
Relative error of output 1 in the simulator: 6.818e-03
Relative error of output 2 in the simulator: 7.960e-03
1 passed
~~~

The forecast was wrong: the kernel passed with the eight units at batch 8, so Tile likely let those loads wait for the last readers. The order of batches 8 and 9 thus does not decide safety. Question: does the new arrival count of gemma_out decide it, if it is set back to two per tile?

In exchange.py line 66 each send takes one semaphore from a fixed list of arrivals, and line 56 does so when no to is given. The change adds the broadcast of part to landing to each tile's z share and output send, so NT = 4 tiles need 3 * 4 = 12 arrivals instead of 2 * 4 = 8. With the old count, the block runs out of arrival semaphores once eight sends are made. arrivals.pop(0) then meets an empty list and the build should refuse the kernel with an IndexError.

~~~diff
--- a/src/gemma/down.py
+++ b/src/gemma/down.py
@@ -44,7 +44,7 @@
 def down(k, behind_products):
     allocate_down(k)
     k.g_m2 = row_gain(k, k.map.tile("x1T", "g_m2", [P, COLS], F32), 1)
-    k.ex_out = open_block(k, "gemma_out", [k.rows["z"], *k.landing], 3 * NT, 6)
+    k.ex_out = open_block(k, "gemma_out", [k.rows["z"], *k.landing], 2 * NT, 6)
     behind = {2: collect, 4: finish}
     def piece(t, c):
         product(k, t, c)
~~~

The build fails before any core runs: a Python IndexError, pop from empty list, raised in src/common/exchange.py when the ninth send of gemma_out asks for an arrival semaphore.

~~~text
tile_stack_pythia_gemma_granited.py: 50 modules, 2472 lines
src/main.py:16: in tile_stack_pythia_gemma_granited_kernel
src/schedule.py:76: in schedule__schedule
src/schedule.py:68: in schedule__gemma_to_granited
src/granited/layers.py:42: in granited_layers__behind_attention
src/granited/mlp.py:44: in granited_mlp__mlp
src/common/order.py:22: in run
src/gemma/down.py:52: in piece
src/gemma/down.py:37: in gemma_down__finish
src/common/exchange.py:89: in root
src/common/exchange.py:66: in direct
E   IndexError: pop from empty list
1 failed
~~~

## Why

In the changed gemma_out each of the 4 tiles makes three sends: part into landing, the z share and the output rows. Each takes one arrival semaphore from the block's list in src/common/exchange.py, and src/gemma/down.py reserves 3 * NT = 12. With 2 * NT the build stopped at line 66 in direct, reached from finish, with an IndexError on the empty list. No run isolates what orders the second write of landing or the loads over w_down.

The first try slipped where a last use later in program order was taken to mean a deadlock: with PLAN's 0 and 8 exchanged the kernel passed.

In these runs a gemma_out list shorter than its sends failed, while the changed version (three, 3 * NT) passed.

Read before the verdict: src/common/plan.py:1-80, src/common/exchange.py:1-80, src/common/arena.py:1-60, src/granited/attention.py:1-80, src/granited/norm.py:1-50, src/granited/attention.py:76-118, src/granited/loads.py:1-60, src/gemma/plan.py:12-86, src/granited/mlp.py:1-60, src/common/stream.py:1-60.
